# Will this change to a Trainium2 kernel pass its check?

The kernel runs 3 model parts in a row (fnetb, mingru, cerebras) on the 8 cores of one Trainium2 chip. It is written with Tile and Bass and kept as a source tree under src/, which a build step joins into one file. The check builds it, runs it in the instruction-level simulator with the race detector on, and compares the outputs with a reference. The source before the change passes.

## The change

~~~diff
--- a/src/common/core.py
+++ b/src/common/core.py
@@ -21,6 +21,7 @@
         self.listed += self.table + self.stream.landed
         self.together = [self.first, self.small, self.late, *self.table]
         self.free = {}
+        self.marks = {}
         self.evacuated = [[] for _ in range(8)]
         self.kept = 0
         self.held = {}
--- a/src/common/stream.py
+++ b/src/common/stream.py
@@ -1,6 +1,6 @@
 from src.common.arena import REGION
 from src.common.tick import Tick, wait, waits
-UNIT, UNITS, SEMS, DEPTH = 1536, REGION["ring"][1] // 1536, 24, 5
+UNIT, UNITS, SEMS, DEPTH = 1536, REGION["ring"][1] // 1536, 24, 6
 class Load:
     def __init__(self, name, source, shape, units, at):
         self.name, self.source, self.shape, self.units, self.at = name, source, shape, units, at
@@ -12,7 +12,7 @@
         self.flying = []
     def list(self, rows):
         for row in rows:
-            if len(row) == 5:
+            if len(row) != 4:
                 self.rows.append(row)
                 continue
             name, source, shape, units = row
@@ -27,7 +27,11 @@
         c = self.core
         for _ in range(min(most, len(self.rows) - self.next)):
             row = self.rows[self.next]
-            if isinstance(row, tuple):
+            if isinstance(row, tuple) and len(row) == 1:
+                if row[0] not in c.marks:
+                    return
+                wait(c.SP, *c.marks[row[0]])
+            elif isinstance(row, tuple):
                 if row[4] not in c.free:
                     return
                 self.hold()
--- a/src/plan.py
+++ b/src/plan.py
@@ -13,9 +13,11 @@
     ins, values = core.ins, core.mem["values"]
     keys = lambda first, last: cerebras.keys(ins, first, last)
     early, later = (lambda a, b: cerebras.values(ins, values, a, b, "values, first half")), (lambda a, b: cerebras.values(ins, values, a, b, "values, second half"))
-    gates = mingru.gates(ins)
-    rows = fnetb.tables(ins) + fnetb.up(ins) + keys(0, 2) + fnetb.down(ins) + keys(2, 8) + gates[:4] + early(0, 8)
-    rows += gates[4:] + mingru.sides(ins) + mingru.up(ins) + mingru.down(ins) + keys(8, 16) + later(8, 16)
-    rows += cerebras.heads(ins) + cerebras.dense(ins)
+    up, down, sides, gated, heads = fnetb.up(ins), fnetb.down(ins), mingru.sides(ins), mingru.up(ins), cerebras.heads(ins)
+    rows = fnetb.tables(ins) + up[:2] + keys(0, 2) + [("pair0",)] + up[2:] + down[:3] + [("shared0",)]
+    rows += down[3:] + keys(2, 7) + [("pair1",)] + keys(7, 8) + mingru.gates(ins) + sides[:3] + [("shared1",)]
+    rows += sides[3:] + early(0, 8) + gated[:2] + [("ends",)] + keys(8, 14) + gated[2:3] + [("pair2",)]
+    rows += gated[3:] + mingru.down(ins) + [("shared2",)] + keys(14, 16) + later(8, 16) + [("pair3",)]
+    rows += heads[:3] + [("rows",)] + heads[3:] + cerebras.dense(ins)
     core.stream.list(rows)
 
--- a/src/schedule.py
+++ b/src/schedule.py
@@ -16,19 +16,17 @@
     plan.stream(c)
     c.turned, c.keys = [], Keys(c)
     gathers = [c.nc.dram_tensor(f"gather{i}", [1024, 768], BF) for i in (0, 1)]
-    with c.section("up to attention"):
+    for e in range(4):
+        c.marks[f"pair{e}"], c.marks[f"shared{e}"] = (c.links.pair[e], 16), (c.links.shared[e], 16)
+    c.marks["ends"] = (c.links.ends, 16)
+    with c.section("all layers"):
         fnet_layer(c)
         gates_part(c, gathers[0])
         gated_part(c)
         attention(c, hand_over(c), gathers[1])
-    stores.store(c, outs[0][:, :], gathers[0][:, :])
-    stores.store(c, outs[1][:, :], gathers[1][:, :])
-    with c.section("output and mlp"):
-        last.load(c)
-        output.exchange(c, output.project(c))
-        c.stream.pump()
-        dense.down(c, dense.up(c, widen.flip(c, widen.normalize(c))))
-        last.finish(c)
+        dense_part(c)
+    for out, gathered in zip(outs, gathers):
+        stores.store(c, out[:, :], gathered[:, :])
     stores.store(c, outs[2][:, :], c.mem["all_y"][:].rearrange("p r d -> p (r d)"))
 def fnet_layer(c):
     tables.load(c)
@@ -94,19 +92,20 @@
     sided = sides.end(c, mem["xt1"], begun)
     carry.exchange(c, joined)
     c.stream.pump()
-    c.keys.flip("aaaaaaaa")
-    counts = trail.trail(c, carry.combine(c, carry.receive(c)), sided)
-    c.keys.flip("aaaa")
+    received = carry.receive(c)
+    c.stream.pump()
+    c.keys.flip("aaaaaa")
+    counts = trail.trail(c, carry.combine(c, received), sided)
     c.stream.pump()
     product = lambda s: out.product(c, s, "go", 6, lambda f: (c.dve, counts[s, f]), "out_bias")
     sums.send(c, 2, product(1))
     product(0)
 def gated_part(c):
     mem = c.mem
-    c.keys.flip("aaa")
+    c.keys.flip("aaaaaa")
     summed = sums.receive(c, 2)
     c.stream.pump()
-    c.keys.flip("aaaa")
+    c.keys.flip("aaaaaa")
     ready = turn_over(c, 2, summed, mingru.EPS, False, mem["xt0"], mingru.MLP_GAIN, keep=mem["keep"])
     counts = gated.up(c, mem["xt0"], ready)
     c.stream.pump()
@@ -120,6 +119,7 @@
     wait(c.POOL, c.dve, d)
     keep = c.mem["keep"]
     v = c.links.fan_out(c.links.rows, c.mem["row_in"][:], lambda r: keep[64 * (r % 2) : 64 * (r % 2) + 64, :])
+    c.marks["rows"] = (c.pool, v)
     c.sliced = c.links.fan_out(c.links.slices, c.mem["x_slice"][:], lambda r: keep[:, 192 * (r % 4) : 192 * (r % 4) + 192])
     c.holds(c.pool, *c.names("keep", "row_in", "x_slice"))
     return v
@@ -145,10 +145,10 @@
     mixed = mix.cached(c, weights.columns(c, d, a))
     preload.preload(c, F.Gelu_apprx_tanh)
     mix.exchange(c, mixed)
-    first_used_later(c)
-def first_used_later(c):
-    tensors = c.names("x_sent", "x_own", "all_x", "end_bias", "wide_rows", "h2_t", "hidden3", "partial", "parts", "y_own", "all_y")
-    c.POOL.clobber_nop([c.POOL.lower_ap(t[:]) for t in tensors])
-    c.pool.by(c.POOL.nop())
-    c.holds(c.pool, *tensors)
+def dense_part(c):
+    last.load(c)
+    output.exchange(c, output.project(c))
+    c.stream.pump()
+    dense.down(c, dense.up(c, widen.flip(c, widen.normalize(c))))
+    last.finish(c)
 
~~~

## Review

The change raises DEPTH to 6, adds one-field rows that make the SP queue wait on marks, and merges two sections. How does the stream class count its semaphores, place its loads in the ring, and use DEPTH?

~~~text
$ cat -n src/common/stream.py | sed -n '1,70p'
1	from src.common.arena import REGION
2	from src.common.tick import Tick, wait, waits
3	UNIT, UNITS, SEMS, DEPTH = 1536, REGION["ring"][1] // 1536, 24, 5
4	class Load:
5	    def __init__(self, name, source, shape, units, at):
6	        self.name, self.source, self.shape, self.units, self.at = name, source, shape, units, at
7	        self.tensor, self.landed, self.ready, self.freed = None, None, 0, None
8	class Stream:
9	    def __init__(self, core):
10	        self.core, self.landed = core, [Tick(core.tc, f"load{i}") for i in range(SEMS)]
11	        self.rows, self.loads, self.by_name, self.next, self.head, self.issued = [], [], {}, 0, 0, 0
12	        self.flying = []
13	    def list(self, rows):
14	        for row in rows:
15	            if len(row) == 5:
16	                self.rows.append(row)
17	                continue
18	            name, source, shape, units = row
19	            if self.head % UNITS + units > UNITS:
20	                self.head += UNITS - self.head % UNITS
21	            load = Load(name, source, shape, units, self.head)
22	            self.head += units
23	            self.rows.append(load)
24	            self.loads.append(load)
25	            self.by_name[name] = load
26	    def pump(self, most=99):
27	        c = self.core
28	        for _ in range(min(most, len(self.rows) - self.next)):
29	            row = self.rows[self.next]
30	            if isinstance(row, tuple):
31	                if row[4] not in c.free:
32	                    return
33	                self.hold()
34	                waits(c.SP, c.free[row[4]])
35	                tick = c.cached[len(self.flying) % len(c.cached)]
36	                self.flying.append((tick, tick.by(c.SP.dma_start(out=row[3], in_=row[1]), 16)))
37	                c.holds(tick, row[2])
38	            elif not self.ring_load(row):
39	                return
40	            self.next += 1
41	    def hold(self):
42	        if len(self.flying) >= DEPTH:
43	            wait(self.core.SP, *self.flying[-DEPTH])
44	    def ring_load(self, load):
45	        c, i = self.core, self.issued
46	        over = [x for x in self.loads[:i] if x.at < load.at + load.units - UNITS and x.at + x.units > load.at - UNITS]
47	        if i >= SEMS:
48	            over.append(self.loads[i - SEMS])
49	        if any(x.freed is None for x in over):
50	            return False
51	        self.hold()
52	        load.tensor = c.mem.place(load.name, "ring", load.at % UNITS * UNIT, load.shape)
53	        for x in over:
54	            wait(c.SP, c.pe, x.freed)
55	        load.landed = self.landed[i % SEMS]
56	        load.ready = load.landed.by(c.SP.dma_start(out=load.tensor[:], in_=load.source), 16)
57	        self.flying.append((load.landed, load.ready))
58	        c.holds(load.landed, load.tensor)
59	        self.issued += 1
60	        return True
61	    def use(self, name):
62	        load = self.by_name[name]
63	        assert load.tensor is not None, f"{name} has not been issued: its place is still taken"
64	        wait(self.core.PE, load.landed, load.ready)
65	        return load.tensor
66	    def free(self, *names):
67	        for name in names:
68	            load = self.by_name[name]
69	            load.freed = self.core.pe.n
70	            self.core.holds(self.core.pe, load.tensor)
~~~

The change alters the order of parts in src/schedule.py. In what order do the parts pump the stream, flip the keys, send and receive?

~~~text
$ cat -n src/schedule.py | sed -n '1,80p'
1	from concourse import mybir
2	from src import plan, stores
3	from src.cerebras import dense, finish as last, heads, intake, mix, out as output, prepare, scores, weights, widen
4	from src.cerebras.keys import BANKS, Keys
5	from src.common import consts, norm, preload, sums
6	from src.common.arena import BF
7	from src.common.core import Core
8	from src.common.flip import flip
9	from src.common.tick import wait, waits
10	from src.fnetb import angles, columns, config as fnetb, down, finish, tables, tokens, up
11	from src.mingru import biases, carry, config as mingru, gates, out, sides, trail, up as gated
12	F = mybir.ActivationFunctionType
13	def run(tc, ins, outs):
14	    c = Core(tc, ins, outs)
15	    plan.place(c)
16	    plan.stream(c)
17	    c.turned, c.keys = [], Keys(c)
18	    gathers = [c.nc.dram_tensor(f"gather{i}", [1024, 768], BF) for i in (0, 1)]
19	    with c.section("up to attention"):
20	        fnet_layer(c)
21	        gates_part(c, gathers[0])
22	        gated_part(c)
23	        attention(c, hand_over(c), gathers[1])
24	    stores.store(c, outs[0][:, :], gathers[0][:, :])
25	    stores.store(c, outs[1][:, :], gathers[1][:, :])
26	    with c.section("output and mlp"):
27	        last.load(c)
28	        output.exchange(c, output.project(c))
29	        c.stream.pump()
30	        dense.down(c, dense.up(c, widen.flip(c, widen.normalize(c))))
31	        last.finish(c)
32	    stores.store(c, outs[2][:, :], c.mem["all_y"][:].rearrange("p r d -> p (r d)"))
33	def fnet_layer(c):
34	    tables.load(c)
35	    consts.load(c)
36	    c.columns.load()
37	    c.stream.pump(most=8)
38	    tables.load_rows(c)
39	    biases.load(c)
40	    prepare.load(c)
41	    c.stream.pump()
42	    consts.build(c)
43	    tables.spread_rows(c)
44	    c.links.greet()
45	    preload.prepare(c)
46	    angles.turn(c, 0)
47	    angles.turn(c, 1)
48	    for k in range(8):
49	        if k + 2 < 8:
50	            angles.turn(c, k + 2)
51	        tokens.add(c, k)
52	    ready = tokens.evacuate(c)
53	    sums.send(c, 0, columns.product(c, 1, ready))
54	    columns.product(c, 0, ready)
55	    preload.preload(c, F.Gelu_apprx_tanh)
56	    c.columns.build()
57	    biases.build(c)
58	    c.keys.flip("aa")
59	    summed = sums.receive(c, 0)
60	    c.stream.pump()
61	    xt = c.mem["xt0"]
62	    c.keys.flip("aaaa")
63	    ready = turn_over(c, 0, summed, fnetb.EPS, True, xt, fnetb.GAIN, fnetb.BIAS)
64	    hid = up.up(c, xt, ready)
65	    c.stream.pump()
66	    sums.send(c, 1, down.product(c, 1, xt, hid))
67	    down.product(c, 0, xt, hid)
68	def turn_over(c, e, ready, eps, centred, xt, gain, bias=None, keep=None):
69	    pieces = norm.halves(c)
70	    v = norm.stats(c, pieces, eps, centred, ready, keep)
71	    return sums.share(c, e, xt, flip(c, xt, norm.scale(c, pieces, centred, v), gain, bias))
72	def gates_part(c, gather):
73	    mem = c.mem
74	    c.keys.flip("aaaaaa")
75	    summed = sums.receive(c, 1)
76	    c.stream.pump()
77	    v = norm.stats(c, norm.halves(c), fnetb.EPS, True, summed)
78	    kept = finish.rows(c, v)
79	    v = finish.mean_square(c, kept, mingru.EPS)
80	    pieces = [mem["keep"][:, 384 * h : 384 * h + 384] for h in (0, 1)]
~~~

The stream reads showed cached ticks shared by index, and hold waiting on flying[-DEPTH]; the change adds the marks to src/common/core.py. What do section, holds and names do, and which semaphores are made there?

~~~text
$ cat -n src/common/core.py | sed -n '1,52p'
1	from src.common.arena import Arena
2	from src.common.columns import Columns
3	from src.common.exchange import Links
4	from src.common.stream import Stream
5	from src.common.tick import Tick
6	class Core:
7	    def __init__(self, tc, ins, outs):
8	        self.tc, self.nc, self.ins, self.outs = tc, tc.nc, ins, outs
9	        nc = tc.nc
10	        self.PE, self.ACT, self.DVE, self.POOL, self.SP = nc.tensor, nc.scalar, nc.vector, nc.gpsimd, nc.sync
11	        self.pe, self.act, self.dve, self.pool = (Tick(tc, n) for n in ("pe", "act", "dve", "pool"))
12	        self.first, self.small, self.late = (Tick(tc, n) for n in ("first", "small", "late"))
13	        self.cached = [Tick(tc, f"cached{i}") for i in range(6)]
14	        self.table = [Tick(tc, f"table{i}") for i in range(5)]
15	        self.mem = Arena(nc)
16	        self.bank = self.mem.banks
17	        self.columns = Columns(self)
18	        self.stream = Stream(self)
19	        self.links = Links(self)
20	        self.listed = [self.pe, self.act, self.dve, self.pool, self.first, self.small, self.late, *self.cached]
21	        self.listed += self.table + self.stream.landed
22	        self.together = [self.first, self.small, self.late, *self.table]
23	        self.free = {}
24	        self.evacuated = [[] for _ in range(8)]
25	        self.kept = 0
26	        self.held = {}
27	    def section(self, name):
28	        return Section(self, name)
29	    def holds(self, tick, *tensors):
30	        assert tick.n > tick.base, tick.name
31	        self.held.update({(id(t), tick.name): (tick, tick.n, t) for t in tensors})
32	    def names(self, *names):
33	        return [self.mem[n] for n in names]
34	class Section:
35	    def __init__(self, core, name):
36	        self.core, self.name = core, name
37	    def __enter__(self):
38	        c = self.core
39	        for t in c.listed:
40	            t.base, t.seen = t.n, {}
41	        self.done, c.held = {}, {}
42	        self.ctx = c.tc.tile_critical(name=self.name, done=self.done)
43	        return self.ctx.__enter__()
44	    def __exit__(self, *error):
45	        c = self.core
46	        for tick, n, t in c.held.values():
47	            n = tick.n if tick in c.together else n
48	            self.done.setdefault((tick.sem, n - tick.base), []).append(t[:])
49	        for t in c.listed:
50	            if t.n > t.base:
51	                self.done.setdefault((t.sem, t.n - t.base), [])
52	        return self.ctx.__exit__(*error)
~~~

The diff of src/schedule.py shows carry.exchange, receive and combine, with one pump among them before the change and two after it. Who waits on ends, and which instructions does receive put before the pumped loads and flips?

~~~text
$ cat -n src/mingru/carry.py | sed -n '1,64p'
1	from concourse import bass, mybir
2	from src.common import ring
3	from src.common.tick import wait
4	A = mybir.AluOpType
5	def in_order(core, tile, width):
6	    half = core.DVE.partition_id() % 2
7	    flat = tile[:].rearrange("p s c -> p (s c)")
8	    return flat[:, bass.ds(half * width, width)], flat[:, bass.ds((1 - half) * width, width)]
9	def join(core, v):
10	    c, V, step = core, core.DVE, core.mem["step"]
11	    first, second = in_order(c, c.mem["last"], 12)
12	    two = lambda ap: ap.rearrange("p (k f) -> p k f", k=2)
13	    wait(V, c.dve, v)
14	    v = c.dve.by(V.tensor_tensor(two(step[:]), two(first), second[:, 0:6].unsqueeze(1).broadcast_to([128, 2, 6]), op=A.mult))
15	    wait(V, c.dve, v)
16	    v = c.dve.by(V.tensor_tensor(step[:, 6:12], step[:, 6:12], second[:, 6:12], op=A.add))
17	    c.holds(c.dve, step, c.mem["last"])
18	    return v
19	def exchange(core, v):
20	    c, mem = core, core.mem
21	    bank = ring.take(c, 7)
22	    wait(c.PE, c.dve, v)
23	    w = c.pe.by(c.PE.transpose(bank[0:12, 0:128], mem["step"][:], mem["ident32"][:]))
24	    wait(c.DVE, c.pe, w)
25	    v = c.dve.by(c.DVE.tensor_copy(mem["step_t"][:], bank[0:12, 0:128]))
26	    ring.done(c, 7, c.dve)
27	    wait(c.POOL, c.dve, v)
28	    c.links.gather(c.links.ends, mem["steps_t"][:], mem["step_t"][:])
29	    c.holds(c.pe, *c.names("step", "ident32"), bank)
30	    c.holds(c.dve, mem["step_t"])
31	    c.holds(c.pool, mem["step_t"])
32	def receive(core):
33	    c, mem = core, core.mem
34	    bank = ring.take(c, 7)
35	    wait(c.PE, *c.links.ends.now)
36	    for r in range(8):
37	        ins = c.PE.transpose(bank[:, 12 * r : 12 * r + 12], mem["steps_t"][:, r, :], mem["ident32"][0:12, 0:12])
38	    c.holds(c.pe, mem["steps_t"], mem["ident32"], bank)
39	    return c.pe.by(ins)
40	def combine(core, received):
41	    c, V, out = core, core.DVE, core.mem["carries"]
42	    steps = c.bank[7][:, 0:96].rearrange("p (r k) -> p r k", r=8)
43	    both = lambda g, at: steps[:, 2 * g : 2 * g + 2, at : at + 6]
44	    slot = lambda g: out[:, g, :].rearrange("p (h c) -> p h c", h=2)
45	    pid = V.partition_id()
46	    V.memset(out[:, 0, :], 0.0)
47	    wait(V, c.pe, received)
48	    v = c.dve.by(V.tensor_copy(slot(1), both(0, 6)))
49	    for g in (1, 2):
50	        wait(V, c.dve, v)
51	        v = c.dve.by(V.tensor_tensor(slot(g + 1), slot(g), both(g, 0), op=A.mult))
52	        wait(V, c.dve, v)
53	        v = c.dve.by(V.tensor_tensor(slot(g + 1), slot(g + 1), both(g, 6), op=A.add))
54	    ring.done(c, 7, c.dve)
55	    wait(V, c.dve, v)
56	    entering = out[:].rearrange("p g c -> p (g c)")[:, bass.ds(pid * 6, 6)]
57	    first, second = in_order(c, c.mem["carry"], 6)
58	    ends, _ = in_order(c, c.mem["last"], 12)
59	    V.tensor_copy(first, entering)
60	    v = c.dve.by(V.tensor_tensor(second, entering, ends[:, 0:6], op=A.mult))
61	    wait(V, c.dve, v)
62	    v = c.dve.by(V.tensor_tensor(second, second, ends[:, 6:12], op=A.add))
63	    c.holds(c.dve, out, *c.names("carry", "last"))
64	    return v
~~~

The schedule read showed calls of Keys.flip at lines 58, 62 and 74, and the diff puts a call with six pieces between carry.receive and carry.combine. Which buffers and engines does Keys.flip use?

~~~text
$ cat -n src/cerebras/keys.py | sed -n '1,29p'
1	from src.common import ring
2	from src.common.tick import wait
3	BANKS = 48
4	class Keys:
5	    def __init__(self, core):
6	        self.core, self.n = core, 0
7	    def flip(self, engines):
8	        c = self.core
9	        out = c.mem["flipped_keys"][:]
10	        for letter in engines:
11	            i, part = divmod(self.n, 3)
12	            w, at = c.stream.use(f"key{i}"), 4 + self.n % 4
13	            bank = ring.take(c, at)
14	            for q in (0, 1):
15	                for s in (0, 1):
16	                    to = bank[:, 256 * q : 256 * q + 256].rearrange("p (f s n) -> p s f n", f=2, s=2)[:, s]
17	                    lhsT = w[:, 2 * part + q, 128 * s : 128 * s + 128]
18	                    ins = c.PE.matmul(to, lhsT=lhsT, rhs=c.mem["ident"][:].rearrange("p (f n) -> p f n", f=2), start=True, stop=True)
19	            v = c.pe.by(ins)
20	            c.holds(c.pe, bank, c.mem["ident"], c.stream.by_name[f"key{i}"].tensor)
21	            if part == 2:
22	                c.stream.free(f"key{i}")
23	            eng, tick = (c.ACT, c.act) if letter == "a" else (c.DVE, c.dve)
24	            wait(eng, c.pe, v)
25	            piece = out[:, 4 * self.n : 4 * self.n + 4, :].rearrange("p f s -> p (f s)")
26	            tick.by(eng.copy(piece, bank[:]) if letter == "a" else eng.tensor_copy(piece, bank[:]))
27	            ring.done(c, at, tick)
28	            c.holds(tick, c.mem["flipped_keys"])
29	            self.n += 1
~~~

The change makes SP wait on pair0. What do tables.load and load_rows load, and on which engine?

~~~text
$ cat -n src/fnetb/tables.py | sed -n '1,34p'
1	from concourse import bass
2	from src.common import consts
3	from src.common.tick import wait
4	def load(core):
5	    c, mem, ins = core, core.mem, core.ins
6	    pid = c.SP.partition_id()
7	    half = pid % 2
8	    x = ins["fnetb_x"].rearrange("(c p) d -> p c d", p=128)
9	    for i in (0, 1):
10	        at, k = slice(512 * i, 512 * i + 512), slice(4 * i, 4 * i + 4)
11	        for name in ("cos_t", "sin_t"):
12	            for slot, first in ((0, half * 128), (1, (1 - half) * 128)):
13	                source = ins[f"fnetb_{name}"][bass.ds(first, 128), at]
14	                c.table[2 * i].by(c.SP.dma_start(out=mem[name][:, slot, at], in_=source), 16)
15	        c.holds(c.table[2 * i], *c.names("cos_t", "sin_t"))
16	        c.table[2 * i + 1].by(c.SP.dma_start(out=mem["x_cols"][:, k, :], in_=x[:, k, bass.ds(half * 384, 384)]), 16)
17	        c.holds(c.table[2 * i + 1], mem["x_cols"])
18	    c.table[4].by(c.SP.dma_start(out=mem["x_rows"][:], in_=ins["fnetb_x"][bass.ds(pid * 128, 128), :]), 16)
19	    c.holds(c.table[4], mem["x_rows"])
20	def load_rows(core):
21	    rows = (("gain_row", "fnetb_g_b0"), ("bias_row", "fnetb_b_b0"), ("down_bias", "fnetb_b_m0down"))
22	    for i, (name, source) in enumerate(rows):
23	        consts.put(core, core.first if i < 2 else core.late, core.ACT, [(name, consts.row(core, source))])
24	def spread_rows(core):
25	    c, mem = core, core.mem
26	    wait(c.PE, *c.first.now)
27	    for i, name in enumerate(("gain", "bias")):
28	        for h in (0, 1):
29	            bank, at = c.bank[2 * i + h], slice(384 * h, 384 * h + 384)
30	            v = c.pe.by(c.PE.matmul(bank[:, 0:384], lhsT=mem["ones"][:], rhs=mem[f"{name}_row"][:, at], start=True, stop=True))
31	            wait(c.ACT, c.pe, v)
32	            c.turned.append((c.act, c.act.by(c.ACT.copy(mem[f"{name}_rows"][:, at], bank[:, 0:384]))))
33	    c.holds(c.pe, *c.names("ones", "gain_row", "bias_row"), *c.bank[0:4])
34	    c.holds(c.act, *c.names("gain_rows", "bias_rows"), *c.bank[0:4])
~~~

The reads place load_rows on ACT, so SP's pair0 wait does not hold it. A new hazard: carry.receive fills bank 7 and combine reads it, with flip("aaaaaa") now in between; after 24 pieces, piece 27 takes 4 + 27 % 4 = bank 7. Does ring.take wait for combine's read?

~~~text
$ cat -n src/common/ring.py | sed -n '1,7p'
1	from src.common.tick import waits
2	def take(core, i):
3	    waits(core.PE, core.evacuated[i])
4	    return core.bank[i]
5	def done(core, i, tick):
6	    core.evacuated[i] = [tick.now]
7	    core.holds(tick, core.bank[i])
~~~

Bank 7 is written by carry.receive, and the piece number decides the collision. Which other lines call keys.flip, ring.take or ring.done, so that the count of 24 pieces before carry.receive and the waits of bank 7 can be settled?

~~~text
$ grep -rnE 'keys\.flip|ring\.(take|done)|evacuated' src
src/schedule.py:58:    c.keys.flip("aa")
src/schedule.py:62:    c.keys.flip("aaaa")
src/schedule.py:74:    c.keys.flip("aaaaaa")
src/schedule.py:82:    c.keys.flip("aaaaaaaaaaaa")
src/schedule.py:97:    c.keys.flip("aaaaaaaa")
src/schedule.py:99:    c.keys.flip("aaaa")
src/schedule.py:106:    c.keys.flip("aaa")
src/schedule.py:109:    c.keys.flip("aaaa")
src/schedule.py:133:        c.keys.flip("ad"[c.keys.n % 2])
src/common/core.py:24:        self.evacuated = [[] for _ in range(8)]
src/common/columns.py:27:        c.evacuated[7] = [c.dve.now]
src/common/ring.py:3:    waits(core.PE, core.evacuated[i])
src/common/ring.py:6:    core.evacuated[i] = [tick.now]
src/fnetb/tokens.py:26:        c.evacuated[4 + j] = [tick.now]
src/fnetb/up.py:18:        bank, at = ring.take(c, i), 0
src/fnetb/up.py:32:        ring.done(c, i, c.act)
src/mingru/gates.py:18:        bank = ring.take(c, i)
src/mingru/gates.py:29:        ring.done(c, i, c.dve)
src/mingru/sides.py:11:    bank = ring.take(c, 4)
src/mingru/sides.py:17:    bank = ring.take(c, 5)
src/mingru/sides.py:21:    bank = ring.take(c, 6)
src/mingru/sides.py:30:        ring.done(c, i, c.act)
src/mingru/up.py:15:        ring.done(c, i, c.dve)
src/mingru/up.py:28:        banks = [ring.take(c, i) for i in used]
src/mingru/carry.py:21:    bank = ring.take(c, 7)
src/mingru/carry.py:26:    ring.done(c, 7, c.dve)
src/mingru/carry.py:34:    bank = ring.take(c, 7)
src/mingru/carry.py:54:    ring.done(c, 7, c.dve)
src/cerebras/dense.py:11:        bank = ring.take(c, 4 + n)
src/cerebras/dense.py:22:        ring.done(c, 4 + n, c.act)
src/cerebras/scores.py:10:        waits(c.PE, c.evacuated[i])
src/cerebras/keys.py:13:            bank = ring.take(c, at)
src/cerebras/keys.py:27:            ring.done(c, at, tick)
~~~

ring.take waits only on the last recorded evacuation, and combine records its own at carry.py line 54, after the new flip. Piece 27 lands on bank 7 while combine may still read it, and pieces 24 to 26 take banks 4 to 6 first. Do the waits in sides.py give banks 4 to 6 an evacuation that could order PE behind DVE's combine?

~~~text
$ cat -n src/mingru/sides.py | sed -n '1,33p'
1	from concourse import mybir
2	from src.common import ring
3	from src.common.project import BOTH, OTHER, OWN, project, tokens
4	from src.common.tick import wait
5	from src.mingru.gates import weight
6	SILU = mybir.ActivationFunctionType.Silu
7	def begin(core, xt):
8	    c = core
9	    for k in range(3):
10	        c.stream.use(f"gy{k}")
11	    bank = ring.take(c, 4)
12	    for f in range(4):
13	        ins = project(c, bank[:, 128 * f : 128 * f + 128], weight(c, "gy", f), xt, OWN)
14	    return c.pe.by(ins)
15	def end(core, xt, begun):
16	    c, side = core, core.mem["side"]
17	    bank = ring.take(c, 5)
18	    for f in range(4):
19	        ins = project(c, bank[:, 128 * f : 128 * f + 128], weight(c, "gy", f), xt, OTHER)
20	    counts = [begun, c.pe.by(ins)]
21	    bank = ring.take(c, 6)
22	    for f in (4, 5):
23	        ins = project(c, bank[:, 256 * (f - 4) : 256 * (f - 4) + 256], weight(c, "gy", f), xt, BOTH)
24	    counts.append(c.pe.by(ins))
25	    c.stream.free(*(f"gy{k}" for k in range(3)))
26	    for i, out in ((4, side[:, 0:4, tokens(OWN)]), (5, side[:, 0:4, tokens(OTHER)]), (6, side[:, 4:6, :])):
27	        wait(c.ACT, c.pe, counts[i - 4])
28	        n = 4 if i < 6 else 2
29	        c.act.by(c.ACT.activation(out, c.bank[i][:].rearrange("p (a t) -> p a t", a=n), SILU))
30	        ring.done(c, i, c.act)
31	    c.holds(c.pe, xt, *c.bank[4:8])
32	    c.holds(c.act, side)
33	    return c.act.n
~~~

The grep showed gates.py taking banks with ring.take and recording DVE evacuations at line 29. Which banks does it take, and can any of its waits place PE behind the later combine?

~~~text
$ cat -n src/mingru/gates.py | sed -n '1,36p'
1	from concourse import mybir
2	from src.common import ring
3	from src.common.project import BOTH, project
4	from src.common.tick import wait
5	from src.mingru import scan
6	from src.mingru.config import U_BIAS
7	A, SIGMOID = mybir.AluOpType, mybir.ActivationFunctionType.Sigmoid
8	def weight(core, name, f):
9	    return lambda k: core.stream.by_name[f"{name}{k // 2}"].tensor[:, k % 2, 128 * f : 128 * f + 128]
10	def forget_and_feed(core, xt, between):
11	    c, mem = core, core.mem
12	    for k in range(3):
13	        c.stream.use(f"gf{k}")
14	        c.stream.use(f"gu{k}")
15	    scanned = []
16	    for f in range(6):
17	        i, r = 5 + f % 3, f % 2
18	        bank = ring.take(c, i)
19	        project(c, bank[:, 0:256], weight(c, "gf", f), xt, BOTH)
20	        v = c.pe.by(project(c, bank[:, 256:512], weight(c, "gu", f), xt, BOTH))
21	        wait(c.ACT, c.pe, v)
22	        if f >= 2:
23	            wait(c.ACT, c.dve, scanned[f - 2])
24	        bias, decay, drop, feed = mem["forget_bias"], mem["decay"][:, r, :], mem["drop"][:, r, :], mem["feed"][:, r, :]
25	        c.ACT.activation(decay, bank[:, 0:256], SIGMOID, bias=bias[:, f : f + 1], scale=1.0)
26	        a = c.act.by(c.ACT.activation(drop, bank[:, 0:256], SIGMOID, bias=bias[:, 6 + f : 7 + f], scale=-1.0))
27	        wait(c.DVE, c.act, a)
28	        fed = c.dve.by(c.DVE.scalar_tensor_tensor(feed, bank[:, 256:512], c.columns.col(U_BIAS, f), drop, op0=A.add, op1=A.mult))
29	        ring.done(c, i, c.dve)
30	        scanned.append(scan.local(c, f, decay, feed, fed))
31	        between(f)
32	    c.stream.free(*(f"g{n}{k}" for n in "fu" for k in range(3)))
33	    c.holds(c.pe, xt, *c.bank[5:8])
34	    c.holds(c.act, *c.names("decay", "drop", "forget_bias"), *c.bank[5:8])
35	    c.holds(c.dve, *c.names("decay", "drop", "feed", "cols"))
36	    return scan.ends(c)
~~~

sides.py lines 29 and 30 give banks 4 to 6 ACT evacuations from before carry.receive, and gates.py uses banks 5 to 7 earlier, so neither puts PE behind combine. Does the check report a race on bank 7?

## Verdict

1. The change raises DEPTH to 6, makes SP wait on marks, merges the sections, and moves a keys flip between carry.receive and carry.combine.
2. SP order: table DMAs precede the first pump (tables.py 14-18), and load_rows goes through ACT. In the new list, each load that pair, shared or ends depends on precedes its mark; the rows mark is refused until hand_over. No cycle was found.
3. DEPTH 6 matches six cached ticks (core.py 13): hold (stream.py 41-43) waits on flying[-6] before a tick is reused.
4. Bank 7: receive (carry.py 34-39) fills bank 7; combine (lines 42-53) reads it on DVE. Previously the eight flips came before receive. Now 2+4+6+12 = 24 pieces precede it, and the six new ones are 24 to 29. Piece 27 takes bank 4 + 27 % 4 = 7 (keys.py 12). ring.take waits only on evacuated[7], still the step_t copy of carry.py 25-26, because combine calls ring.done at line 54, after the flip. PE therefore writes bank 7 with nothing ordering it after DVE's reads.
5. This weighs most: a data race, likely reported between piece 27's matmul and combine.

Forecast: data race.

## The check

~~~text
tile_stack_fnetb_mingru_cerebras.py: 52 modules, 1641 lines
E   concourse.bass_interp.WorkerRaceCondition: Worker process crashed during simulation: 1 (exit code 1), 2 (exit code 1), 3 (exit code 1), 4 (exit code 1), 5 (exit code 1), 6 (exit code 1), 7 (exit code 1), 8 (exit code 1)
E   Worker 1 raised bass_rust.PsumBankConflict: PSUM bank conflict (core 0): PE WRITE(bank7) and the earlier DVE READ(bank7) both use PSUM bank 7, partitions 0-31, and nothing orders them: the earlier instruction is DVE instruction #101 and engine PE is only synchronized with DVE instructions through #95. Two engines may not access one 2048-byte PSUM bank within the same 32-partition quadrant at the same time, reads included and whether or not their bytes overlap (here partitions 0-127 on DVE and 0-127 on PE): the bank is one single-ported RAM per partition and the hardware does not arbitrate. On trn2 the NEFF runs to completion and NRT reports TRAINIUM_NC_ERROR_TYPE_PSUM_COLLISION (NRT_EXEC_COMPLETED_WITH_ERR, code 1004), a colliding read can return corrupted data and a colliding Activation or DVE write is mostly dropped; measured for every pairing of a PE write, an Activation read or write and a DVE read or write in one block, clean across quadrants and across banks. Order the two with a semaphore wait, or put them on different banks. (neuron-cc's scheduler fences such pairs, in a 
E   Prior Instruction I-3328 : DVE TensorTensor wait:S[dve]>=67 out=[dt.float32@timed_kernel/carries_135_set+36:[[48, 128], [1, 12]]] in=[dt.float32@timed_kernel/carries_135_set+36:[[48, 128], [1, 12]], dt.float32@bank7_set+54:[[512, 128], [12, 2], [1, 6]]] op=AluOpType.add  update:S[dve]++1 layer=timed_kernel
E   Current Instruction I-3296 :  PE Matmult wait:S[load13]>=32 out=[dt.float32@bank7_set:[[512, 128], [128, 2], [1, 64]]] in=[dt.bfloat16@timed_kernel/ident_95_set:[[128, 128], [1, 128]], dt.bfloat16@timed_kernel/key9_2158_set:[[1536, 128], [1, 128]]] start_tensor_calc=True stop_tensor_calc=True tile_size=(128, 128) tile_position=(0, 0)  layer=timed_kernel
E   Prior READ AP: PhysicalAccessPattern(ap=[[512, 128], [12, 2], [1, 6]], offset=54, dtype=dt.float32, dynamic_ap_info=None, memref='bank7', memsetref='bank7_set', shape_register=None, bass_ap=None)
E   Current WRITE AP: PhysicalAccessPattern(ap=[[512, 128], [128, 2], [1, 64]], offset=0, dtype=dt.float32, dynamic_ap_info=None, memref='bank7', memsetref='bank7_set', shape_register=None, bass_ap=None)
E   Prior Instruction Traceback:
E     File "test_sim_stack_fnetb_mingru_cerebras.py", line 1161, in test_tile_stack_fnetb_mingru_cerebras
E       _rtest()
E     File "test_sim_stack_fnetb_mingru_cerebras.py", line 867, in test_tile_stack_fnetb_mingru_cerebras
E       _ret = tile_stack_fnetb_mingru_cerebras_kernel(tc, ins, outs)
E     File "src/main.py:17, in tile_stack_fnetb_mingru_cerebras_kernel
E       schedule__run(tc, ins, outs)
E     File "src/schedule.py:24, in schedule__run
E       schedule__gates_part(c, gathers[0])
E     File "src/schedule.py:98, in schedule__gates_part
E       counts = mingru_trail__trail(c, mingru_carry__combine(c, received), sided)
E     File "src/mingru/carry.py:53, in mingru_carry__combine
E       v = c.dve.by(V.tensor_tensor(slot(g + 1), slot(g + 1), both(g, 6), op=mingru_carry__A.add))
E   Current Instruction Traceback:
E     File "test_sim_stack_fnetb_mingru_cerebras.py", line 1161, in test_tile_stack_fnetb_mingru_cerebras
E       _rtest()
E     File "test_sim_stack_fnetb_mingru_cerebras.py", line 867, in test_tile_stack_fnetb_mingru_cerebras
E       _ret = tile_stack_fnetb_mingru_cerebras_kernel(tc, ins, outs)
E     File "src/main.py:17, in tile_stack_fnetb_mingru_cerebras_kernel
E       schedule__run(tc, ins, outs)
E     File "src/schedule.py:24, in schedule__run
E       schedule__gates_part(c, gathers[0])
E     File "src/schedule.py:97, in schedule__gates_part
E       c.keys.flip("aaaaaa")
E     File "src/cerebras/keys.py:18, in flip
E       ins = c.PE.matmul(to, lhsT=lhsT, rhs=c.mem["ident"][:].rearrange("p (f n) -> p f n", f=2), start=True, stop=True)
E   (The other workers' errors are in this exception's `raised`, and on stderr.)
1 failed
~~~

## Finding the cause

The check reported PE's write of bank 7 from the flip against DVE's read at carry.py line 53, with PE synchronised with DVE through instruction 95 only. One remedy moves the flip behind combine. Does trail.py use a bank or a PE instruction that such an order would disturb?

~~~text
$ cat -n src/mingru/trail.py | sed -n '1,18p'
1	from concourse import mybir
2	from src.common.tick import wait
3	A = mybir.AluOpType
4	def trail(core, carried, sided):
5	    c, mem, V = core, core.mem, core.DVE
6	    wait(V, c.dve, carried)
7	    wait(V, c.act, sided)
8	    counts = {}
9	    for s in (1, 0):
10	        at = slice(128 * s, 128 * s + 128)
11	        for f in range(6):
12	            t = mem["trail"][:, f % 2, at]
13	            v = c.dve.by(V.scalar_tensor_tensor(t, mem["product"][:, f, at], mem["carry"][:, s, f : f + 1], mem["state"][:, f, at], op0=A.mult, op1=A.add))
14	            wait(V, c.dve, v)
15	            counts[s, f] = c.dve.by(V.tensor_tensor(mem["hidden"][:, f, at], t, mem["side"][:, f, at], op=A.mult))
16	    c.holds(c.dve, *c.names("trail", "product", "state", "carry", "side", "hidden"))
17	    c.free["values, second half"] = [c.dve.now]
18	    return counts
~~~

The remedy under study calls combine before the flip, so that ring.take sees its evacuation. Beside carry.py, which lines use a PSUM bank directly, where a key piece could meet an unrecorded reader?

~~~text
$ grep -rnE 'bank\[|banks|\.bank\b' src
src/common/sums.py:8:            ins = c.PE.matmul(c.bank[2 * s + h][:, 0:384], lhsT=lhsT, rhs=rhs(h), start=i == 0, stop=i == len(terms) - 1)
src/common/sums.py:10:    c.holds(c.pe, c.bank[2 * s], c.bank[2 * s + 1])
src/common/sums.py:15:    a = c.act.by(c.ACT.copy(out[:, 0:384], c.bank[2 * s][:, 0:384]))
src/common/sums.py:17:    d = c.dve.by(c.DVE.tensor_copy(out[:, 384:768], c.bank[2 * s + 1][:, 0:384]))
src/common/sums.py:18:    c.holds(c.act, out, c.bank[2 * s])
src/common/sums.py:19:    c.holds(c.dve, out, c.bank[2 * s + 1])
src/common/sums.py:34:        ins = c.PE.matmul(c.bank[h][:, 0:384], lhsT=c.mem["ident"][:], rhs=came[:, 384 * h : 384 * h + 384], start=False, stop=True, skip_group_check=True)
src/common/sums.py:36:    c.holds(c.pe, came, c.mem["ident"], c.bank[0], c.bank[1])
src/common/flip.py:19:            ins = c.PE.matmul(c.bank[h][:, 128 * i : 128 * i + 128], lhsT=rows[:, at : at + 128], rhs=ident[:], start=True, stop=True)
src/common/flip.py:27:            ins = gained(c, h, xt[:, 0, j, :], c.bank[h][:, 128 * i : 128 * i + 128], c.columns.col(gain, j), c.columns.col(bias, j) if bias else None)
src/common/flip.py:29:        c.holds(tick, xt, c.bank[h], c.mem["cols"])
src/common/norm.py:7:    return [core.bank[h][:, 0:384] for h in (0, 1)]
src/common/arena.py:9:        self.banks = [nc.alloc_psum_tensor(f"bank{i}", [128, 512], F32) for i in range(8)]
src/common/core.py:16:        self.bank = self.mem.banks
src/common/columns.py:24:        v = c.pe.by(c.PE.matmul(c.bank[7][:, 0:n], lhsT=mem["vecs"][0:n, :], rhs=mem["ident"][0:n, 0:n], start=True, stop=True))
src/common/columns.py:26:        c.dve.by(c.DVE.tensor_copy(mem["cols"][:, 0:n], c.bank[7][:, 0:n]))
src/common/columns.py:28:        c.holds(c.pe, mem["vecs"], mem["ident"], c.bank[7])
src/common/columns.py:29:        c.holds(c.dve, mem["cols"], c.bank[7])
src/common/ring.py:4:    return core.bank[i]
src/common/ring.py:7:    core.holds(tick, core.bank[i])
src/fnetb/down.py:9:        out, columns = c.bank[2 * s + h][:, 0:384], slice(384 * h, 384 * h + 384)
src/fnetb/down.py:18:    c.holds(c.pe, mem["hidden"], c.bank[2 * s], c.bank[2 * s + 1])
src/fnetb/tokens.py:10:        ins = c.PE.matmul(c.bank[4 + j][:], lhsT=lhsT, rhs=mem["angles"][:, k, :], start=k == 0, stop=k == 7)
src/fnetb/tokens.py:16:        bank = c.bank[4 + j]
src/fnetb/tokens.py:19:            c.DVE.tensor_copy(out[:, j, 0:256], bank[:, 0:256])
src/fnetb/tokens.py:20:            c.dve.by(c.DVE.tensor_scalar(out[:, j, 256:512], bank[:, 256:512], -1.0, None, op0=mybir.AluOpType.mult))
src/fnetb/tokens.py:23:            c.ACT.copy(out[:, j, 0:256], bank[:, 0:256])
src/fnetb/tokens.py:24:            c.act.by(c.ACT.activation(out[:, j, 256:512], bank[:, 256:512], COPY, scale=-1.0))
src/fnetb/tokens.py:28:    c.holds(c.pe, *c.names("x_cols", "angles"), *c.bank[0:7])
src/fnetb/angles.py:3:    c, mem, bank = core, core.mem, core.bank[k % 4]
src/fnetb/angles.py:8:        ins = c.PE.matmul(bank[:, 128 * i : 128 * i + 128], lhsT=t, rhs=mem["ident"][:], start=True, stop=True)
src/fnetb/angles.py:12:        c.turned.append((c.act, c.act.by(c.ACT.copy(mem["angles"][:, k, :], bank[:]))))
src/fnetb/angles.py:15:        c.turned.append((c.dve, c.dve.by(c.DVE.tensor_copy(mem["angles"][:, k, :], bank[:]))))
src/fnetb/tables.py:29:            bank, at = c.bank[2 * i + h], slice(384 * h, 384 * h + 384)
src/fnetb/tables.py:30:            v = c.pe.by(c.PE.matmul(bank[:, 0:384], lhsT=mem["ones"][:], rhs=mem[f"{name}_row"][:, at], start=True, stop=True))
src/fnetb/tables.py:32:            c.turned.append((c.act, c.act.by(c.ACT.copy(mem[f"{name}_rows"][:, at], bank[:, 0:384]))))
src/fnetb/tables.py:33:    c.holds(c.pe, *c.names("ones", "gain_row", "bias_row"), *c.bank[0:4])
src/fnetb/tables.py:34:    c.holds(c.act, *c.names("gain_rows", "bias_rows"), *c.bank[0:4])
src/fnetb/up.py:23:            ins = project(c, bank[:, at : at + size], lambda k: w[k][:, 128 * f : 128 * f + 128], xt, slots)
src/fnetb/up.py:29:            ins = c.ACT.activation(hidden[:, f, tokens(slots)], bank[:, at : at + size], GELU, bias=c.columns.col(UP_BIAS, f), scale=1.0)
(115 lines in all)
~~~

Which banks does mingru.up take, and which evacuations does it record or wait for?

~~~text
$ cat -n src/mingru/up.py | sed -n '1,43p'
1	from concourse import mybir
2	from src.common import ring
3	from src.common.project import BOTH, OTHER, OWN, project, tokens, width
4	from src.common.tick import wait, waits
5	A, SILU = mybir.AluOpType, mybir.ActivationFunctionType.Silu
6	def weight(w, f):
7	    return lambda k: w[k // 3][:, k % 3, 128 * f : 128 * f + 128]
8	def multiply(core, banks, gate, up, opened, out, v):
9	    c = core
10	    wait(c.ACT, c.pe, v)
11	    a = c.act.by(c.ACT.activation(opened, gate, SILU))
12	    wait(c.DVE, c.act, a)
13	    c.dve.by(c.DVE.tensor_tensor(out, up.rearrange("p (a t) -> p a t", a=2), opened.rearrange("p (a t) -> p a t", a=2), op=A.mult))
14	    for i in banks:
15	        ring.done(c, i, c.dve)
16	    return c.dve.n
17	def up(core, xt, ready):
18	    c, mem = core, core.mem
19	    w = {n: [c.stream.use(f"{n}{k}") for k in range(2)] for n in ("mg", "mu")}
20	    steps = [(p, OWN) for p in (0, 1)] + [(p, BOTH) for p in (2, 3)] + [(p, OTHER) for p in (0, 1)]
21	    counts, last = {}, [0, 0]
22	    waits(c.PE, ready[0])
23	    for n, (p, slots) in enumerate(steps):
24	        if n == 2:
25	            waits(c.PE, ready[1])
26	        size, whole = width(slots), slots is BOTH
27	        used = ((6, 7), (4, 5))[n - 2] if whole else ((4,), (5,), None, None, (6,), (7,))[n]
28	        banks = [ring.take(c, i) for i in used]
29	        for j, name in enumerate(("mg", "mu")):
30	            for f in (0, 1):
31	                at = size * f + (0 if whole else 2 * size * j)
32	                ins = project(c, banks[j if whole else 0][:, at : at + size], weight(w[name], 2 * p + f), xt, slots)
33	        v, r = c.pe.by(ins), n % 2
34	        wait(c.ACT, c.dve, last[r])
35	        gate, rest = (banks[0][:, 0:512], banks[1][:, 0:512]) if whole else (banks[0][:, 0:256], banks[0][:, 256:512])
36	        last[r] = multiply(c, used, gate, rest, mem["opened"][:, r, 0 : 2 * size], mem["hidden"][:, 2 * p : 2 * p + 2, tokens(slots)], v)
37	        for s in range(slots.start, slots.stop):
38	            counts[p, s] = last[r]
39	    c.stream.free(*(f"{n}{k}" for n in ("mg", "mu") for k in range(2)))
40	    c.holds(c.pe, xt, *c.bank[4:8])
41	    c.holds(c.act, mem["opened"], *c.bank[4:8])
42	    c.holds(c.dve, mem["opened"], mem["hidden"])
43	    return counts
~~~

The attention loop now begins with piece 42 where it began with piece 43 before, so the loop flips piece 42 as well; the bank of a piece, 4 + n % 4, stays the same. For which banks does scores.py wait at line 10?

~~~text
$ cat -n src/cerebras/scores.py | sed -n '1,33p'
1	from concourse import mybir
2	from src.common.tick import wait, waits
3	from src.cerebras.keys import BANKS
4	A = mybir.AluOpType
5	def cached(core, keys, q):
6	    c, mem = core, core.mem
7	    assert keys.n == BANKS
8	    wait(c.PE, c.act, q)
9	    for i in range(4, 8):
10	        waits(c.PE, c.evacuated[i])
11	    for f in range(192):
12	        ins = c.PE.matmul(c.bank[1][:, f : f + 1], lhsT=mem["flipped_keys"][:, f, :], rhs=mem["q_t"][:, f : f + 1], start=True, stop=True)
13	    wait(c.DVE, c.pe, c.pe.by(ins))
14	    c.holds(c.pe, *c.names("flipped_keys", "q_t"), c.bank[1])
15	    v = c.dve.by(c.DVE.tensor_copy(mem["scores"][:], c.bank[1][:, 0:192]))
16	    c.holds(c.dve, mem["scores"], c.bank[1])
17	    return v
18	def multiply(core, q, k):
19	    c, mem = core, core.mem
20	    wait(c.DVE, c.act, q)
21	    wait(c.DVE, c.dve, k)
22	    v = c.dve.by(c.DVE.tensor_tensor(mem["qk"][:], mem["q_t"][:], mem["k_t"][:], op=A.mult))
23	    c.holds(c.dve, *c.names("q_t", "k_t", "qk"))
24	    return v
25	def new(core, multiplied):
26	    c, mem = core, core.mem
27	    wait(c.PE, c.dve, multiplied)
28	    for i in range(3):
29	        lhsT = mem["qk"][:].rearrange("p (b h) -> p h b", h=3)[:, i]
30	        ins = c.PE.matmul(c.bank[2][0:64, i : i + 1], lhsT=lhsT, rhs=mem["ones32"][:], start=True, stop=True)
31	    v = c.pe.by(ins)
32	    c.holds(c.pe, *c.names("qk", "ones32"), c.bank[2])
33	    return v
~~~

Which bank does intake.flip use, and does it wait for the last key pieces' evacuation?

~~~text
$ cat -n src/cerebras/intake.py | sed -n '1,32p'
1	from src.common import norm
2	from src.common.flip import gained
3	from src.common.tick import wait
4	from src.cerebras.config import BIAS, EPS, GAIN
5	def normalize(core, arrived):
6	    c, x = core, core.mem["row_in"]
7	    pieces = [x[:, 0:384], x[:, 384:768]]
8	    v = norm.stats(c, pieces, EPS, True, [(c.pool, arrived)] * 2, of="_in")
9	    wait(c.ACT, c.pool, arrived)
10	    counts = norm.scale(c, pieces, True, v, of="_in")
11	    c.holds(c.dve, x)
12	    c.holds(c.act, x)
13	    return counts
14	def flip(core, counts):
15	    c, mem = core, core.mem
16	    wait(c.PE, c.dve, counts[0])
17	    wait(c.PE, c.act, counts[1])
18	    flipped = []
19	    for h in (0, 1):
20	        for i in range(3):
21	            at = 128 * (3 * h + i)
22	            ins = c.PE.matmul(c.bank[h][:, 64 * i : 64 * i + 64], lhsT=mem["rows_in"][:, at : at + 128], rhs=mem["ident"][0:64, 0:64], start=True, stop=True)
23	        flipped.append(c.pe.by(ins))
24	    for h, eng, tick in ((0, c.DVE, c.dve), (1, c.ACT, c.act)):
25	        wait(eng, c.pe, flipped[h])
26	        for i in range(3):
27	            for j in (3 * h + i, 6 + 3 * h + i):
28	                ins = gained(c, h, mem["h_t"][:, j, :], c.bank[h][:, 64 * i : 64 * i + 64], c.columns.col(GAIN, j), c.columns.col(BIAS, j))
29	        tick.by(ins)
30	        c.holds(tick, mem["h_t"], c.bank[h], mem["cols"])
31	    c.holds(c.pe, *c.names("rows_in", "ident"), c.bank[0], c.bank[1])
32	    return [c.dve.now, c.act.now]
~~~

turn_over calls the common flip after key pieces. Which banks does src/common/flip.py use, and how does it order PE with earlier readers?

~~~text
$ cat -n src/common/flip.py | sed -n '1,30p'
1	from concourse import mybir
2	from src.common.tick import wait
3	A = mybir.AluOpType
4	IDENTITY = mybir.ActivationFunctionType.Identity
5	def gained(core, act, out, piece, gain, bias):
6	    if act:
7	        return core.ACT.activation(out, piece, IDENTITY, bias=bias if bias is not None else 0.0, scale=gain)
8	    if bias is None:
9	        return core.DVE.tensor_scalar(out, piece, gain, None, op0=A.mult)
10	    return core.DVE.tensor_scalar(out, piece, gain, bias, op0=A.mult, op1=A.add)
11	def flip(core, xt, counts, gain, bias=None):
12	    c, rows, ident = core, core.mem["rows"], core.mem["ident"]
13	    wait(c.PE, c.dve, counts[0])
14	    wait(c.PE, c.act, counts[1])
15	    flipped = []
16	    for h in (0, 1):
17	        for i in range(3):
18	            at = 128 * (3 * h + i)
19	            ins = c.PE.matmul(c.bank[h][:, 128 * i : 128 * i + 128], lhsT=rows[:, at : at + 128], rhs=ident[:], start=True, stop=True)
20	        flipped.append(c.pe.by(ins))
21	    c.holds(c.pe, rows, ident)
22	    for h, eng, tick in ((0, c.DVE, c.dve), (1, c.ACT, c.act)):
23	        wait(eng, c.pe, flipped[h])
24	        wait(eng, *c.links.lent.now)
25	        for i in range(3):
26	            j = 3 * h + i
27	            ins = gained(c, h, xt[:, 0, j, :], c.bank[h][:, 128 * i : 128 * i + 128], c.columns.col(gain, j), c.columns.col(bias, j) if bias else None)
28	        tick.by(ins)
29	        c.holds(tick, xt, c.bank[h], c.mem["cols"])
30	    return [c.dve.now, c.act.now]
~~~

heads.py projects query, key and value after the last key pieces. Which banks does it use, and which waits order PE with the ACT or DVE evacuations of those banks?

~~~text
$ cat -n src/cerebras/heads.py | sed -n '1,44p'
1	from concourse import mybir
2	from src.common.tick import wait, waits
3	from src.cerebras.config import K_BIAS, Q_BIAS
4	A = mybir.AluOpType
5	IDENTITY = mybir.ActivationFunctionType.Identity
6	def of_head(ap, i):
7	    return ap.rearrange("p (b h) -> p h b", h=3)[:, i]
8	def query_and_key(core, ready):
9	    c, mem, counts = core, core.mem, {}
10	    waits(c.PE, ready)
11	    for bank, n in ((2, "q"), (3, "k")):
12	        w = [c.stream.use(f"c{n}{k}") for k in range(3)]
13	        for i in range(3):
14	            for k in range(12):
15	                lhsT = w[k // 4][:, k % 4, 128 * i : 128 * i + 128]
16	                ins = c.PE.matmul(c.bank[bank][:, 64 * i : 64 * i + 64], lhsT=lhsT, rhs=mem["h_t"][:, k, :], start=k == 0, stop=k == 11)
17	        counts[n] = c.pe.by(ins)
18	        c.stream.free(*(f"c{n}{k}" for k in range(3)))
19	    wait(c.ACT, c.pe, counts["q"])
20	    wait(c.DVE, c.pe, counts["k"])
21	    for i in range(3):
22	        at = slice(64 * i, 64 * i + 64)
23	        a = c.ACT.activation(of_head(mem["q_t"][:], i), c.bank[2][:, at], IDENTITY, bias=c.columns.col(Q_BIAS, i), scale=1.0)
24	        d = c.DVE.tensor_scalar(of_head(mem["k_t"][:], i), c.bank[3][:, at], c.columns.col(K_BIAS, i), None, op0=A.add)
25	    c.act.by(a)
26	    c.dve.by(d)
27	    c.holds(c.pe, mem["h_t"], c.bank[2], c.bank[3])
28	    c.holds(c.act, mem["q_t"], mem["cols"], c.bank[2])
29	    c.holds(c.dve, mem["k_t"], mem["cols"], c.bank[3])
30	    return c.act.n, c.dve.n
31	def value(core):
32	    c, mem, out = core, core.mem, core.bank[0][0:64, 0:384]
33	    w = [c.stream.use(f"cv{k}") for k in range(3)]
34	    wait(c.PE, *c.late.now)
35	    c.PE.matmul(out, lhsT=mem["ones"][:, 0:64], rhs=mem["v_bias"][:], start=True, stop=False)
36	    for k in range(12):
37	        ins = c.PE.matmul(out, lhsT=mem["h_t"][:, k, :], rhs=w[k // 4][:, k % 4, :], start=False, stop=k == 11)
38	    v = c.pe.by(ins)
39	    c.stream.free(*(f"cv{k}" for k in range(3)))
40	    wait(c.ACT, c.pe, v)
41	    c.act.by(c.ACT.copy(mem["new_v"][:], out))
42	    c.holds(c.pe, *c.names("h_t", "ones", "v_bias"), c.bank[0])
43	    c.holds(c.act, mem["new_v"], c.bank[0])
44	    return c.act.n
~~~

heads.py lists its banks 0, 2 and 3, scores.py waits on the recorded evacuations of banks 4 to 7, and trail.py has DVE instructions without a bank, so an earlier combine disturbs none of these. Does the check pass when combine precedes the flip, so that ring.take on bank 7 meets combine's own count?

The message names PE's matmul of keys.py line 18 writing bank 7 and DVE's earlier read of bank 7 at carry.py line 53, with PE synchronised with DVE through instruction 95 and the read being 101. The change put keys.flip("aaaaaa") at schedule.py line 97 between carry.receive, which fills bank 7, and carry.combine, which reads it. With 2+4+6+12 = 24 pieces before, piece 27 takes bank 4 + 27 % 4 = 7. Its ring.take waits on evacuated[7], which still holds the step_t copy of carry.py lines 25 and 26, because combine calls ring.done at line 54, after the flip. PE then overwrites the bank unordered with DVE's read.

~~~diff
--- a/src/schedule.py
+++ b/src/schedule.py
@@ -94,8 +94,9 @@
     c.stream.pump()
     received = carry.receive(c)
     c.stream.pump()
+    carried = carry.combine(c, received)
     c.keys.flip("aaaaaa")
-    counts = trail.trail(c, carry.combine(c, received), sided)
+    counts = trail.trail(c, carried, sided)
     c.stream.pump()
     product = lambda s: out.product(c, s, "go", 6, lambda f: (c.dve, counts[s, f]), "out_bias")
     sums.send(c, 2, product(1))
~~~

The bank 7 conflict should be gone, since piece 27 then waits for combine's recorded DVE count. The kernel likely passes; the merged section and the longer SP queue have not yet been seen running past this point, so a later fault there is the remaining risk.

~~~text
tile_stack_fnetb_mingru_cerebras.py: 52 modules, 1642 lines
Relative error of output 0 in the simulator: 3.646e-03
Relative error of output 1 in the simulator: 6.318e-03
Relative error of output 2 in the simulator: 7.431e-03
1 passed
~~~

The fix was run again with one part left out at a time (lines of the changed kernel):
- src/schedule.py:97: needed; without it: E   NameError: name 'carried' is not defined
- src/schedule.py:98: needed; without it: E   concourse.bass_interp.WorkerRaceCondition: Worker process crashed during simulation: 1 (exit code 1), 2 (exit code 1), 3 (exit code 1), 4 (exit code 1), 5 (exit code 1), 6 (exit code 1), 7 (exit c

## Why

The change issued keys.flip("aaaaaa") between carry.receive and carry.combine in src/schedule.py. With 24 pieces flipped earlier, piece 27 takes bank 7, which receive fills on PE and combine reads on DVE. Its ring.take waited on evacuated[7], which still held the count recorded in carry.exchange: combine, called after the flip, records its own at src/mingru/carry.py line 54. The failing run reported PsumBankConflict between PE's write at keys.py line 18 and DVE's read at carry.py line 53. Calling combine before the same flip, with the rest of the change kept, passed.

In the failing check, a key flip that took bank 7 was issued between receive and combine; in the source before the change and in the version that passed, no key flip was issued between those two calls.

Read before the verdict: src/common/stream.py:1-70, src/schedule.py:1-80, src/common/core.py:1-52, src/mingru/carry.py:1-64, src/cerebras/keys.py:1-29, src/fnetb/tables.py:1-34, src/common/ring.py:1-7, src/mingru/sides.py:1-33, src/mingru/gates.py:1-36.
